# Will this change to a Trainium2 kernel pass its check?

The kernel runs 3 model parts in a row (gemma1b, dsv2, olmo1) on the 8 cores of one Trainium2 chip. It is written with Tile and Bass and kept as a source tree under src/, which a build step joins into one file. The check builds it, runs it in the instruction-level simulator with the race detector on, and compares the outputs with a reference. The source before the change passes.

## The change

~~~diff
--- a/src/common/exchange.py
+++ b/src/common/exchange.py
@@ -2,7 +2,7 @@
 from concourse.libnrt import get_dma_mask_from_physical, logical_to_physical_core_id, PhysicalAddress
 CHIP = [list(range(8))]
 class Round:
-    OPEN = 3
+    OPEN = 5
     def __init__(self, tc, into):
         self.tc, self.into, self.open = tc, into, []
     def __enter__(self):
--- a/src/dsv2/attn_out.py
+++ b/src/dsv2/attn_out.py
@@ -7,9 +7,9 @@
     a, z = (FIRST, OWN) if second else (0, FIRST)
     t = z - a
     parts, n = ((m.sums0, m.sums1), SPLIT) if second else ((m.sumsx,), TILES)
-    sq, out, root = (m.sqb, m.h2b, m.rsb) if second else (m.sqa, m.h2a, m.rsa)
-    banks, total = ((b[7], b[5]), b[6]) if second else ((b[0],), b[1])
-    uses = [*parts, m.x1, sq, root, out, m.y0a, c.ident, c.ones, c.gain, c.eps, total, *banks] + [m.hall2a, m.ha] * second
+    sq, outs, root = (m.sqb, (m.h2b0, m.h2b1), m.rsb) if second else (m.sqa, (m.h2a,), m.rsa)
+    banks, total = ((b[2], b[4]), b[5]) if second else ((b[0],), b[1])
+    uses = [*parts, m.x1, sq, root, *outs, m.y0a, c.ident, c.ones, c.gain, c.eps, total, *banks] + [m.hall2a, m.ha] * second
     with lanes.section("dsv2.attn_out", uses) as s:
         pe, act, dve = s.pe, s.act, s.dve
         s.warm()
@@ -28,8 +28,7 @@
             squared.append(act.up(norms.squares(nc, sq[:, tiles, :], m.x1[:, tiles, a:z])))
             nc.vector.wait_ge(dve.sem, x1)
             gains = norms.over_tokens(gain(c, "dsv2_g_m")[:, tiles], t)
-            sent = dve.up(nc.vector.tensor_tensor(out[:, tiles, :], m.x1[:, tiles, a:z], gains, ALU.mult))
-        s.free(dve, sent, out)
+            s.free(dve, dve.up(nc.vector.tensor_tensor(outs[i][:], m.x1[:, tiles, a:z], gains, ALU.mult)), outs[i])
         if second:
             s.free(dve, ffn_pack(nc, s, m), m.ha)
         for k in range(TILES):
--- a/src/dsv2/ffn.py
+++ b/src/dsv2/ffn.py
@@ -59,10 +59,9 @@
 def pack(nc, s, m):
     return s.dve.up(nc.vector.tensor_copy(m.ha[:].rearrange("p n (c t) -> p c n t", c=8), m.hall2a[:]))
 def pack_more(env, m):
-    for half, out in enumerate((m.hb0, m.hb1)):
-        with env.lanes.section("dsv2.pack_more", [m.hall2b, out]) as s:
-            tiles = slice(SPLIT * half, SPLIT * half + SPLIT)
-            s.dve.up(env.nc.vector.tensor_copy(out[:].rearrange("p n (c t) -> p c n t", c=8), m.hall2b[:, :, tiles, :]))
+    for arrived, out in ((m.hall2b0, m.hb0), (m.hall2b1, m.hb1)):
+        with env.lanes.section("dsv2.pack_more", [arrived, out]) as s:
+            s.dve.up(env.nc.vector.tensor_copy(out[:].rearrange("p n (c t) -> p c n t", c=8), arrived[:]))
 def lift_piece(env, m, first, last, split=0):
     nc, banks = env.nc, env.banks[:6] if split else env.banks[5 : 5 + min(3, last - first)]
     with env.lanes.section("dsv2.lift", [m.hb0, m.hb1, m.gate0, m.gate1, m.up0, m.up1, m.rootsb, m.act, m.hidb, *banks]) as s:
--- a/src/dsv2/plan.py
+++ b/src/dsv2/plan.py
@@ -46,13 +46,15 @@
     "sums1": (A + 27712, [128, 8, 8, 26], BF16),
     "x1": (A + 32480, [128, 16, 32], F32),
     "h2a": (A + 16352, [128, 16, 6], BF16),
-    "h2b": (A + 16544, [128, 16, 26], BF16),
+    "h2b0": (A + 16544, [128, 8, 26], BF16),
+    "h2b1": (A + 16960, [128, 8, 26], BF16),
     "rsa": (A + 13280, [128, 6], F32),
     "rsb": (A + 13312, [128, 26], F32),
     "rootsa": (CONST + 6112, [128, 8, 6], F32),
     "rootsb": (CONST + 2592, [128, 8, 26], F32),
     "hall2a": (A + 3328, [128, 8, 16, 6], BF16),
-    "hall2b": (A + 4864, [128, 8, 16, 26], BF16),
+    "hall2b0": (A + 4864, [128, 8, 8, 26], BF16),
+    "hall2b1": (A + 8192, [128, 8, 8, 26], BF16),
     "ha": (A + 17504, [128, 16, 48], BF16),
     "hb0": (A + 37088, [128, 8, 208], BF16),
     "hb1": (A + 40416, [128, 8, 208], BF16),
--- a/src/gemma1b/plan.py
+++ b/src/gemma1b/plan.py
@@ -65,7 +65,7 @@
     "partb": (A, [128, 8, 9, 16], BF16),
     "sumsa0": (A + 20544, [128, 8, 5, 32], BF16),
     "sumsa1": (A + 23104, [128, 8, 4, 32], BF16),
-    "sumsb": (A + 49792, [128, 8, 9, 16], BF16),
+    "sumsb": (W + 140800, [128, 8, 9, 16], BF16),
     "fold": (A + 11520, [128, 9, 32], F32),
     "fsq": (A + 12672, [128, 9, 32], BF16),
     "nat": (A + 20736, [128, 1152], BF16),
--- a/src/schedule.py
+++ b/src/schedule.py
@@ -112,7 +112,6 @@
         stream.gate()
         stream.batch(lifts[0])
         g_ffn.lift_waiting(env, g, 0, 1, 2)
-        warm.section(env, env.banks[7], 4)
         g_fold.start(env, g, 0)
         g_fold.start(env, g, 1)
         g_fold.finish(env, g, False, d.y0a)
@@ -140,7 +139,8 @@
     d_scores.run(env, d, g_ffn.lower_waiting(env, g))
 def dsv2_out(env, d, g, o):
     stream = env.stream
-    with Round(env.tc, [d.sumsx[:], d.sums0[:], d.sums1[:], d.hall2a[:], d.hall2b[:], g.sumsb[:], d.rootsa[:], d.rootsb[:]]) as r:
+    into = [d.sumsx[:], d.sums0[:], d.sums1[:], d.hall2a[:], d.hall2b0[:], d.hall2b1[:], d.rootsa[:], d.rootsb[:], g.sumsb[:]]
+    with Round(env.tc, into) as r:
         d_mix.start(env, d)
         r.scatter(0, d.partx[:])
         d_mix.products(env, d, 0)
@@ -150,12 +150,13 @@
         d_attn_out.run(env, d, False)
         r.gather(3, d.h2a[:])
         r.gather(6, d.rsa[:], "R p t -> S p R t")
+        d_attn_out.run(env, d, True)
+        r.gather(4, d.h2b0[:])
+        r.gather(5, d.h2b1[:])
+        r.gather(7, d.rsb[:], "R p t -> S p R t")
+        stream.sent(env.lanes)
         g_ffn.leave_lower(env, g)
-        r.scatter(5, g.partb[:])
-        d_attn_out.run(env, d, True)
-        r.gather(4, d.h2b[:])
-        r.gather(7, d.rsb[:], "R p t -> S p R t")
-        stream.sent(env.lanes)
+        r.scatter(8, g.partb[:])
         env.nc.scalar.preload_act_table_set(SILU)
         d_ffn.lift(env, d)
 def dsv2_ffn(env, d, g, o):
@@ -164,16 +165,9 @@
     stream.batch(*d_layer.lower_loads(env, d))
     more = o_layer.loads(env, o)
     stream.run((more["k"][:2], more["k"][2:]))
-    env.nc.scalar.preload_act_table_set(LOG_EXP)
-    warm.section(env, env.banks[7], 6)
-    g_fold.start(env, g)
     d_ffn.pack_more(env, d)
-    g_fold.finish(env, g, True, env.c.y0t)
-    env.nc.scalar.preload_act_table_set(SILU)
-    warm.section(env, env.banks[6], 4)
     d_ffn.lift_piece(env, d, 0, 3, split=SPLIT)
     d_ffn.lower(env, d)
-    g_output.rows(env, g)
 def settle(env, *last):
     env.nc.sync.clobber_nop([env.nc.sync.lower_ap(t[:]) for t in last])
 def tail(env, g, d, o, outs):
@@ -186,8 +180,7 @@
         env.stream.gate()
         more = o_layer.loads(env, o)
         env.stream.run((more["qkv"][:1], more["qkv"][1:]))
-        g_output.own(env, g, y0)
-        r.to_rank0(6, g.nat[:48, :], g_output.place(y0))
+        g_fold.start(env, g)
         d_ffn.lift_piece(env, d, 3, 6)
         nc.scalar.preload_act_table_set(LOG_EXP)
         d_fold.first(env, d)
@@ -200,8 +193,12 @@
         env.stream.run((more["v"][:2], more["v"][2:], more["wo"]))
         r.scatter(5, d.y1t[:, :, 0:6].rearrange("p (s n) t -> p s n t", s=8))
         o_scores.prepare(env, o)
+        g_fold.finish(env, g, True, env.c.y0t)
         for chunk in range(4):
             o_cache.run(env, o, chunk)
+        g_output.rows(env, g)
+        g_output.own(env, g, y0)
+        r.to_rank0(6, g.nat[:48, :], g_output.place(y0))
         d_ffn.lower_piece(env, d, 0, 4)
         o_token.run(env, o)
         d_ffn.lower_piece(env, d, 4, 9)
@@ -219,10 +216,10 @@
         r.to_rank0(7, d.nat0[:32, :], g_output.place(y1[0]))
         on_rank0(tc, lambda: d_output.store(env, y1, 0, outs[1]))
         d_fold.second(env, d, 1)
+        o_output.project(env, o)
+        r.to_rank0(9, o.y[:48, :], o_output.place(o.rows))
         d_output.rows(env, d, 1, outs[1], g_output.place)
         r.to_rank0(8, d.nat1[:32, :], g_output.place(y1[1]))
-        o_output.project(env, o)
-        r.to_rank0(9, o.y[:48, :], o_output.place(o.rows))
         o_output.store_own(env, o, outs[2])
         settle(env, d.sumsa, d.down, o.hall, o.mix, d.nat0, d.sumsb0, d.sumsb1, o.pt, o.p, o.new, o.st, o.s, o.hp, o.t, o.inv, o.vt, o.qr, o.prod,
                d.hidb, d.partb0, d.partb1, o.k0, o.k1, o.k2, o.k3, o.v0, o.v1, o.v2, o.v3, o.wq, o.wk, o.wv, *env.banks[:6])
~~~

## Review

The diff moves steps in src/schedule.py, among them g_fold.start, g_fold.finish, g_output and the scatter of g.partb. In what order do dsv2_out, dsv2_ffn and tail in src/schedule.py run their steps before the change?

~~~text
$ cat -n src/schedule.py | sed -n '138,217p'
138	        d_keys.run(env, d)
139	    env.nc.gpsimd.tensor_copy(env.c.y0t[:, :, :OWN], d.y0a[:])
140	    d_scores.run(env, d, g_ffn.lower_waiting(env, g))
141	def dsv2_out(env, d, g, o):
142	    stream = env.stream
143	    with Round(env.tc, [d.sumsx[:], d.sums0[:], d.sums1[:], d.hall2a[:], d.hall2b[:], g.sumsb[:], d.rootsa[:], d.rootsb[:]]) as r:
144	        d_mix.start(env, d)
145	        r.scatter(0, d.partx[:])
146	        d_mix.products(env, d, 0)
147	        r.scatter(1, d.part0[:])
148	        d_mix.products(env, d, 1)
149	        r.scatter(2, d.part1[:])
150	        d_attn_out.run(env, d, False)
151	        r.gather(3, d.h2a[:])
152	        r.gather(6, d.rsa[:], "R p t -> S p R t")
153	        g_ffn.leave_lower(env, g)
154	        r.scatter(5, g.partb[:])
155	        d_attn_out.run(env, d, True)
156	        r.gather(4, d.h2b[:])
157	        r.gather(7, d.rsb[:], "R p t -> S p R t")
158	        stream.sent(env.lanes)
159	        env.nc.scalar.preload_act_table_set(SILU)
160	        d_ffn.lift(env, d)
161	def dsv2_ffn(env, d, g, o):
162	    stream = env.stream
163	    stream.gate()
164	    stream.batch(*d_layer.lower_loads(env, d))
165	    more = o_layer.loads(env, o)
166	    stream.run((more["k"][:2], more["k"][2:]))
167	    env.nc.scalar.preload_act_table_set(LOG_EXP)
168	    warm.section(env, env.banks[7], 6)
169	    g_fold.start(env, g)
170	    d_ffn.pack_more(env, d)
171	    g_fold.finish(env, g, True, env.c.y0t)
172	    env.nc.scalar.preload_act_table_set(SILU)
173	    warm.section(env, env.banks[6], 4)
174	    d_ffn.lift_piece(env, d, 0, 3, split=SPLIT)
175	    d_ffn.lower(env, d)
176	    g_output.rows(env, g)
177	def settle(env, *last):
178	    env.nc.sync.clobber_nop([env.nc.sync.lower_ap(t[:]) for t in last])
179	def tail(env, g, d, o, outs):
180	    nc, tc = env.nc, env.tc
181	    y0, y1 = g_output.buffer(env), d_output.buffers(env)
182	    into = [d.sumsa[:], o.hall[:], o.mixall[:], d.sumsb0[:], d.sumsb1[:], o.res[:], y0[:], y1[0][:], y1[1][:], o.rows[:], o.roots[:]]
183	    with Round(tc, into) as r:
184	        r.scatter(0, d.parta[:])
185	        env.stream.sent(env.lanes)
186	        env.stream.gate()
187	        more = o_layer.loads(env, o)
188	        env.stream.run((more["qkv"][:1], more["qkv"][1:]))
189	        g_output.own(env, g, y0)
190	        r.to_rank0(6, g.nat[:48, :], g_output.place(y0))
191	        d_ffn.lift_piece(env, d, 3, 6)
192	        nc.scalar.preload_act_table_set(LOG_EXP)
193	        d_fold.first(env, d)
194	        o_entry.start(env, o, d.y1t)
195	        r.gather(1, o.h[:])
196	        o_entry.finish(env, o)
197	        r.gather(10, o.rs[:], "R p t -> S p R t")
198	        env.stream.sent(env.lanes)
199	        env.stream.gate()
200	        env.stream.run((more["v"][:2], more["v"][2:], more["wo"]))
201	        r.scatter(5, d.y1t[:, :, 0:6].rearrange("p (s n) t -> p s n t", s=8))
202	        o_scores.prepare(env, o)
203	        for chunk in range(4):
204	            o_cache.run(env, o, chunk)
205	        d_ffn.lower_piece(env, d, 0, 4)
206	        o_token.run(env, o)
207	        d_ffn.lower_piece(env, d, 4, 9)
208	        r.scatter(3, d.partb0[:])
209	        d_ffn.lower_piece(env, d, 9, 14, o_scores.products(env, o, each=4))
210	        o_scores.weights(env, o)
211	        d_ffn.lower_piece(env, d, 14, 16)
212	        r.scatter(4, d.partb1[:])
213	        o_scores.flip(env, o)
214	        o_mix.run(env, o)
215	        r.gather(2, o.mix[:])
216	        on_rank0(tc, lambda: g_output.store(env, y0, outs[0], after=r.last_send()))
217	        d_fold.second(env, d, 0)
~~~

The old order is shown: fold start and finish run in dsv2_ffn at 169 and 171, before tail; the change moves both into tail, behind the qkv run at 188, finish also behind the run at 200, and places sumsb at W + 140800. The diff names o_layer.loads and W. Which bytes of W do the olmo tiles of src/olmo1/plan.py take?

~~~text
$ cat -n src/olmo1/plan.py | sed -n '1,75p'
1	from src.common.arena import BF16, CONST, F32, WEIGHT as W, WORK as A
2	TABLE = {
3	    **{f"k{i}": (W + 71424 + 6144 * i, [128, 24, 128], BF16) for i in range(4)},
4	    **{f"v{i}": (W + 46848 + 6144 * i, [128, 24, 128], BF16) for i in range(4)},
5	    "wq": (W + 96000, [128, 16, 256], BF16),
6	    "wk": (W + 104192, [128, 16, 256], BF16),
7	    "wv": (W + 138752, [128, 16, 256], BF16),
8	    "wo0": (W + 112384, [128, 8, 256], BF16),
9	    "wo1": (W + 146944, [128, 8, 256], BF16),
10	    "mean": (A + 3264, [128, 6], F32),
11	    "cen": (A + 2496, [128, 16, 6], F32),
12	    "sq": (A + 20320, [128, 16, 6], BF16),
13	    "rs": (A + 20704, [128, 6], F32),
14	    "roots": (CONST + 6304, [128, 8, 6], F32),
15	    "h": (A + 20512, [128, 16, 6], BF16),
16	    "hall": (A + 13280, [128, 8, 16, 6], BF16),
17	    "hp": (A + 17504, [128, 16, 48], BF16),
18	    "qk": (A + 14816, [128, 192], BF16),
19	    "turned": (A + 15200, [128, 192], F32),
20	    "qr": (A + 15968, [128, 192], BF16),
21	    "vt": (A + 16352, [128, 96], F32),
22	    "prod": (A + 16736, [128, 96], F32),
23	    "s": (A + 17120, [128, 96], F32),
24	    "st": (A + 17504, [128, 16], F32),
25	    "p": (A + 17568, [128, 128], BF16),
26	    "inv": (A + 17824, [128, 96], F32),
27	    "ps": (A + 11520, [128, 128], BF16),
28	    "pt": (A + 11776, [128, 2, 96], BF16),
29	    "new": (A + 18528, [128, 128], F32),
30	    "t": (A + 19040, [128, 96], F32),
31	    "mix": (A + 19424, [128, 2, 48], BF16),
32	    "mixall": (A + 52256, [128, 8, 2, 48], BF16),
33	    "res": (A + 30400, [128, 8, 2, 6], BF16),
34	    "yt": (A + 30592, [128, 96], BF16),
35	    "rows": (A + 7424, [128, 1792], BF16),
36	    "y": (A + 31296, [128, 256], BF16),
37	}
~~~

Answered: wv at line 7 runs from W + 138752 for 16 * 256 * 2 = 8192 bytes to W + 146944. The new sumsb, W + 140800 for 8 * 9 * 16 * 2 = 2304 bytes to W + 143104, lies wholly inside it. Hazard one is this overlap. When does o_layer.loads, called at schedule.py 165 and 187, write wv?

~~~text
$ cat -n src/olmo1/layer.py | sed -n '1,50p'
1	from src.olmo1.config import CHUNK
2	def loads(env, m):
3	    rows = lambda name: env.ins["olmo1_" + name].rearrange("(k p) n -> p k n", p=128)
4	    cache = lambda name: env.ins["olmo1_" + name].rearrange("b h (s j) e -> (h s) b (j e)", j=2)
5	    wide = lambda t: t[:].rearrange("p (b x) e -> p b (x e)", x=2)
6	    chunks = lambda cached, tensors: [(t, cached[:, CHUNK // 2 * i : CHUNK // 2 * (i + 1), :], wide(t)) for i, t in enumerate(tensors)]
7	    wo = rows("w_o")
8	    return {
9	        "k": chunks(cache("k_past"), (m.k0, m.k1, m.k2, m.k3)),
10	        "qkv": [(m.wq, rows("w_q")), (m.wk, rows("w_k")), (m.wv, rows("w_v"))],
11	        "v": chunks(cache("v_past"), (m.v0, m.v1, m.v2, m.v3)),
12	        "wo": [(m.wo0, wo[:, 0:8, :]), (m.wo1, wo[:, 8:16, :])],
13	    }
~~~

The overlap of sumsb and wv is set, and layer.py 10 lists wv in the qkv group. The other side of hazard one is the reader of sumsb. The diff calls g_fold.start and g_fold.finish; does either read sumsb in src/gemma1b/fold.py, and on which engine?

~~~text
$ cat -n src/gemma1b/fold.py | sed -n '1,60p'
1	from src.common import ffn, norms
2	from src.common.consts import ALU, gain
3	from src.gemma1b.config import FIRST, OWN, SPLIT, TILES
4	PARTS = ((0, SPLIT), (SPLIT, TILES))
5	def _view(m, second):
6	    a, z = (FIRST, OWN) if second else (0, FIRST)
7	    return z - a, m.fsq[:, :, : z - a], m.fold[:, :, : z - a]
8	def start(env, m, part=None):
9	    nc, c, second = env.nc, env.c, part is None
10	    t, sq, yg = _view(m, second)
11	    (a, z), sums, bank = ((0, TILES), m.sumsb, env.banks[7]) if second else (PARTS[part], (m.sumsa0, m.sumsa1)[part], env.banks[7 - part])
12	    with env.lanes.section("gemma.fold", [sums, m.fold, m.fsq, c.ident, c.gain, bank]) as s:
13	        s.warm()
14	        full = ffn.fold(nc, s.pe, c.ident, bank[:, : (z - a) * t], lambda r: sums[:, r, :, :])
15	        y = bank[:, : (z - a) * t].rearrange("p (n t) -> p n t", n=z - a)
16	        nc.scalar.wait_ge(s.pe.sem, full)
17	        got = s.act.up(norms.squares(nc, sq[:, a:z, :], y))
18	        s.free(s.act, got, m.fsq)
19	        nc.vector.wait_ge(s.act.sem, got)
20	        s.dve.up(nc.vector.tensor_tensor(yg[:, a:z, :], y, norms.over_tokens(gain(c, "gemma1b_g_m2")[:, a:z], t), ALU.mult))
21	def finish(env, m, second, out):
22	    nc, c, bank = env.nc, env.c, env.banks[6 if second else 5]
23	    t, sq, yg = _view(m, second)
24	    x1 = m.x1b if second else m.x1
25	    eps2 = m.eps2[:, FIRST:] if second else m.eps2[:, :FIRST]
26	    with env.lanes.section("gemma.folded", [m.fold, m.fsq, m.rs2, m.eps2, x1, out, c.ident, c.ones, bank]) as s:
27	        s.warm()
28	        nc.tensor.matmul(bank[:, :t], c.ident[:, :], eps2, start=True, stop=False)
29	        for k in range(TILES):
30	            last = nc.tensor.matmul(bank[:, :t], c.ones[:, :], sq[:, k, :], start=False, stop=k == TILES - 1)
31	        root = norms.root(nc, s, m.rs2[:, :t], bank[:, :t], 0.0, (s.pe, s.pe.up(last)))
32	        nc.vector.wait_ge(s.act.sem, root)
33	        scaled = s.dve.up(nc.vector.tensor_tensor(yg, yg, norms.over_tiles(m.rs2[:, :t], TILES), ALU.mult))
34	        nc.vector.wait_ge(s.dve.sem, scaled)
35	        dst = out[:, :, FIRST:] if out is c.y0t else out[:]
36	        s.free(s.dve, s.dve.up(nc.vector.tensor_tensor(dst, yg, x1[:], ALU.add)), out)
37	        s.tick(s.dve)
~~~

Answered: layer.py 10 loads wv in the qkv group; fold.py 14 reads sumsb on the tensor engine, in a section with no wv among its uses. With the change that start follows the qkv run in tail. Where are the stream, the arena and the lifetimes of tiles defined: which classes and functions in src/common?

~~~text
$ grep -rnE '^(class|    def|def) |release|alloc|priority' src/common
src/common/warm.py:2:def spin(nc, c, bank, count):
src/common/warm.py:7:def section(env, bank, count):
src/common/arena.py:5:class Arena:
src/common/arena.py:6:    def __init__(self, nc, stack):
src/common/arena.py:12:    def lay(self, prefix, table):
src/common/arena.py:19:            out[name] = self.nc.alloc_sbuf_tensor_at(f"{prefix}_{name}", shape, dtype, offset=self.base + at)
src/common/arena.py:21:def half(bank):
src/common/stream.py:1:class Stream:
src/common/stream.py:4:    def __init__(self, tc):
src/common/stream.py:6:        self.sems = [tc.alloc_semaphore(f"stream{i}") for i in range(self.DEPTH)]
src/common/stream.py:7:        self.left, self.ticks, self.need = tc.alloc_semaphore("left"), 0, 0
src/common/stream.py:8:    def sent(self, lanes, pause=(), arrived=()):
src/common/stream.py:19:    def gate(self):
src/common/stream.py:21:    def batch(self, *loads, queue=None):
src/common/stream.py:33:    def _cut(self, tensor, source, *dst):
src/common/stream.py:42:    def run(self, batches):
src/common/stream.py:45:def pieces(tensor, source, cuts, dst=None):
src/common/tables.py:2:def quarter_turn(half):
src/common/tables.py:10:def positions():
src/common/order.py:2:class Engine:
src/common/order.py:3:    def __init__(self, engines, line, engine):
src/common/order.py:5:    def wait_ge(self, sem, count):
src/common/order.py:11:    def flush(self):
src/common/order.py:15:    def __getattr__(self, name):
src/common/order.py:29:class Engines:
src/common/order.py:30:    def __init__(self, nc):
src/common/order.py:34:    def __getattr__(self, name):
src/common/order.py:36:class Line:
src/common/order.py:37:    def __init__(self, section, sem):
src/common/order.py:41:    def learn(self, sem, count):
src/common/order.py:46:    def touch(self, ins, operands):
src/common/order.py:49:    def up(self, ins):
src/common/order.py:57:class Section:
src/common/order.py:58:    def __init__(self, tc, engines, name, sems, uses):
src/common/order.py:62:    def __enter__(self):
src/common/order.py:68:    def free(self, line, count, *tensors):
src/common/order.py:71:    def warm(self):
src/common/order.py:73:    def tick(self, line):
src/common/order.py:77:    def _users(self, name):
src/common/order.py:84:    def __exit__(self, *exc):
(91 lines in all)
~~~

The list shows raw SBUF tensors placed in arena.py 19, the stream in stream.py and sections in order.py, with learn, touch and free there. Offsets may overlap, so the order of the accesses matters. What makes a load of stream.run in tail wait: a gate, a semaphore, or a tile?

~~~text
$ cat -n src/common/stream.py | sed -n '1,60p'
1	class Stream:
2	    DEPTH = 8
3	    TURN = 24000
4	    def __init__(self, tc):
5	        self.tc, self.turn = tc, 0
6	        self.sems = [tc.alloc_semaphore(f"stream{i}") for i in range(self.DEPTH)]
7	        self.left, self.ticks, self.need = tc.alloc_semaphore("left"), 0, 0
8	    def sent(self, lanes, pause=(), arrived=()):
9	        pool = self.tc.nc.gpsimd
10	        if arrived:
11	            pool.keepalive_nop([pool.lower_ap(t[:]) for t in arrived])
12	        with lanes.section("sent", list(pause[:1])) as s:
13	            s.pool.up(self.tc.nc.gpsimd.nop())
14	            for t in pause:
15	                self.tc.nc.gpsimd.wait_ge(s.pool.sem, s.pool.n)
16	                s.pool.up(self.tc.nc.gpsimd.memset(t[:], 0.0))
17	            self.tc.nc.gpsimd.nop().then_inc(self.left, 1)
18	        self.ticks += 1
19	    def gate(self):
20	        self.need = self.ticks
21	    def batch(self, *loads, queue=None):
22	        queue = queue or self.tc.nc.sync
23	        sem = self.sems[self.turn % self.DEPTH]
24	        loads = [piece for load in loads for piece in self._cut(*load)]
25	        tensors = list({id(load[0]): load[0] for load in loads}.values())
26	        with self.tc.tile_critical(name=f"load{self.turn}", done={(sem, 16 * len(loads)): [t[:] for t in tensors]}):
27	            if self.need:
28	                queue.wait_ge(self.left, self.need)
29	                self.need = 0
30	            for tensor, source, *dst in loads:
31	                queue.dma_start(dst[0] if dst else tensor[:], source).then_inc(sem, 16)
32	        self.turn += 1
33	    def _cut(self, tensor, source, *dst):
34	        into = dst[0] if dst else tensor[:]
35	        if len(into.shape) < 3:
36	            return [(tensor, source, into)]
37	        rows, row = into.shape[1], 2 * into.shape[0] // 16
38	        for n in into.shape[2:]:
39	            row *= n
40	        step = max(1, self.TURN // row)
41	        return [(tensor, source[:, at : min(at + step, rows)], into[:, at : min(at + step, rows)]) for at in range(0, rows, step)]
42	    def run(self, batches):
43	        for loads in batches:
44	            self.batch(*loads)
45	def pieces(tensor, source, cuts, dst=None):
46	    dst = tensor[:] if dst is None else dst
47	    edges = [0, *cuts, source.shape[1]]
48	    return [(tensor, source[:, a:z, :], dst[:, a:z, :]) for a, z in zip(edges, edges[1:])]
~~~

Where the sumsb arrival is put is still open: the diff moves it from scatter slot 5 to 8 of Round, and it moves OPEN from 3 to 5. What does src/common/exchange.py do on receive?

~~~text
$ cat -n src/common/exchange.py | sed -n '1,80p'
1	from concourse import mybir
2	from concourse.libnrt import get_dma_mask_from_physical, logical_to_physical_core_id, PhysicalAddress
3	CHIP = [list(range(8))]
4	class Round:
5	    OPEN = 3
6	    def __init__(self, tc, into):
7	        self.tc, self.into, self.open = tc, into, []
8	    def __enter__(self):
9	        self.ctx = self.tc.collective(replica_groups=CHIP, shared_outs=self.into, sems=2 * len(self.into))
10	        self.cc = self.ctx.__enter__()
11	        return self
12	    def __exit__(self, *exc):
13	        if exc[0] is None:
14	            self._end(0)
15	        return self.ctx.__exit__(*exc)
16	    def _end(self, but):
17	        while len(self.open) > but:
18	            sem, mine = self.open.pop(0)
19	            self.cc.wait_inc(sem, self.tc.nc.gpsimd.remote_dma_broadcast_local_sem_inc, acquire_for_writing=[mine], block_collective=True)
20	    def _send(self, i, mine, **how):
21	        self._end(self.OPEN)
22	        ended = self.cc.sems[len(self.into) + i]
23	        count = self.cc.remote_dma_broadcast_einops(self.into[i], mine, remote_sem=self.cc.sems[i], local_sem=ended, **how)
24	        self.open.append((ended, mine))
25	        self.cc.wait_inc(self.cc.sems[i], count, acquire=[self.into[i]])
26	    def gather(self, i, mine, pattern="R p n t -> S p R n t"):
27	        self._send(i, mine, repeat=pattern)
28	    def scatter(self, i, mine, pattern="R p S n t -> S p R n t"):
29	        self._send(i, mine, rearrange=pattern)
30	    def last_send(self):
31	        return self.cc.last_trigger
32	    def to_rank0(self, i, mine, place):
33	        tc, cc, every = self.tc, self.cc, self.into[i]
34	        for arm in tc.SwitchCoreId(engines=[mybir.EngineType.Pool], n=128):
35	            rank = arm.logical % 8
36	            if rank:
37	                pid, rid, mask = _route(arm, 0)
38	                cc.remote_dma(place(rank), mine, remote_sem=cc.sems[i], pid=pid, routing_id=rid, dma_engine_mask=mask)
39	            else:
40	                phys = [logical_to_physical_core_id(arm.logical + r, arm.node_id_4) for r in range(8)]
41	                total = sum(get_dma_mask_from_physical(p, phys[0]).bit_count() for p in phys[1:])
42	                cc.wait_inc(cc.sems[i], total, acquire=[every])
43	def _route(arm, rank):
44	    phys = logical_to_physical_core_id(arm.logical - arm.logical % 8 + rank, arm.node_id_4)
45	    to = PhysicalAddress.from_phys(phys, node_id=arm.node_id_4)
46	    return to.pnc, to.rid, get_dma_mask_from_physical(int(arm) % 128, phys)
47	def on_rank0(tc, body):
48	    for arm in tc.SwitchCoreId(engines=[mybir.EngineType.SP], n=128):
49	        if arm.logical % 8 == 0:
50	            body()
~~~

Section and Line in src/common/order.py carry the order of the compute engines, named by the previous list. What does a Section tell Tile about its uses, so that the order of sumsb and wv can be decided?

~~~text
$ cat -n src/common/order.py | sed -n '1,80p'
1	ENGINES = {"pe": "tensor", "act": "scalar", "dve": "vector", "pool": "gpsimd"}
2	class Engine:
3	    def __init__(self, engines, line, engine):
4	        self.engines, self.line, self.engine, self.waits = engines, line, engine, []
5	    def wait_ge(self, sem, count):
6	        if self.engines.section:
7	            self.waits.append((sem, count))
8	            self.engines.section.lines[self.line].learn(sem, count)
9	        else:
10	            self.engine.wait_ge(sem, count)
11	    def flush(self):
12	        for sem, count in self.waits:
13	            self.engine.wait_ge(sem, count)
14	        self.waits = []
15	    def __getattr__(self, name):
16	        op = getattr(self.engine, name)
17	        section = self.engines.section
18	        if not section or not callable(op):
19	            return op
20	        def call(*args, **kwargs):
21	            first, self.waits = self.waits[:1], self.waits[1:]
22	            self.flush()
23	            ins = op(*args, **kwargs)
24	            for sem, count in first:
25	                ins.wait_op(sem, count, "sem-ge")
26	            section.lines[self.line].touch(ins, [*args, *kwargs.values()])
27	            return ins
28	        return call if name not in ("lower_ap", "preload_act_table_set") else op
29	class Engines:
30	    def __init__(self, nc):
31	        self.nc, self.section = nc, None
32	        for line, name in ENGINES.items():
33	            setattr(self, name, Engine(self, line, getattr(nc, name)))
34	    def __getattr__(self, name):
35	        return getattr(self.nc, name)
36	class Line:
37	    def __init__(self, section, sem):
38	        self.section, self.sem, self.n = section, sem, 0
39	        self.order, self.open, self.last = {}, [], {}
40	        self.known, self.marks = {}, [{}]
41	    def learn(self, sem, count):
42	        for line in self.section.lines.values():
43	            if line.sem is sem:
44	                seen = {**(line.marks[count] if count <= line.n else {}), line: count}
45	                self.known |= {other: max(n, self.known.get(other, 0)) for other, n in seen.items()}
46	    def touch(self, ins, operands):
47	        self.order[ins.ins.name] = at = len(self.order)
48	        self.open += [(at, x.tensor.name) for x in operands if hasattr(x, "tensor")]
49	    def up(self, ins):
50	        ins.then_inc(self.sem, 1)
51	        self.n += 1
52	        at = self.order.get(ins.ins.name, -1)
53	        self.last |= {name: self.n for i, name in self.open if i <= at}
54	        self.open = [(i, name) for i, name in self.open if i > at]
55	        self.marks.append({**self.known, self: self.n})
56	        return self.n
57	class Section:
58	    def __init__(self, tc, engines, name, sems, uses):
59	        self.tc, self.engines, self.name, self.uses, self.done = tc, engines, name, list(uses), {}
60	        self.lines = {e: Line(self, sems[e]) for e in ENGINES}
61	        self.early = set()
62	    def __enter__(self):
63	        self.pe, self.act, self.dve, self.pool = self.lines.values()
64	        self.ctx = self.tc.tile_critical(name=self.name, done=self.done)
65	        self.ctx.__enter__()
66	        self.engines.section = self
67	        return self
68	    def free(self, line, count, *tensors):
69	        self.done.setdefault((line.sem, count), []).extend(t[:] for t in tensors)
70	        self.early |= {id(t) for t in tensors}
71	    def warm(self):
72	        self.pool.up(self.tc.nc.gpsimd.nop())
73	    def tick(self, line):
74	        engine = getattr(self.engines, next(ENGINES[e] for e in ENGINES if self.lines[e] is line))
75	        engine.wait_ge(line.sem, line.n)
76	        line.up(engine.nop())
77	    def _users(self, name):
78	        users = [(line, line.last[name]) for line in self.lines.values() if name in line.last]
79	        users = users or [(line, line.n) for line in self.lines.values() if line.n]
80	        for line, n in users:
~~~

Order.py passes uses to tile_critical, while stream.py 26 to 31 loads wv after its tracked predecessors, in program order. So wv is written before the fold reads sumsb; the data is gone. Which check in lib/concourse tells a reader that its bytes now belong to another tensor, if any?

~~~text
$ grep -rnE '(class \w*(Error|Exception))|[Oo]verwritten|[Cc]lobbered|[Ss]tale|another tensor|other tensor|uninitiali[sz]ed|unwritten' lib/concourse
(library or docs, not printed)
~~~

Those lines decided nothing on re-use of bytes; line 176 of lib/concourse/timeline_sim.py has a field check_uninitialized_reads, true by default. What do the pages in docs say of raw tensors at overlapping offsets, and of a read after another tensor wrote there?

~~~text
$ grep -rnE 'overlap|alloc_sbuf_tensor_at|another tensor|uninitiali[sz]ed|unwritten|same bytes|owner' docs
(library or docs, not printed)
~~~

Line 154 of docs/trainium-docs/programming-models/02-tile.md says that Tile treats tensors that alloc_sbuf_tensor_at placed on shared bytes under different names as aliases, and orders accesses to them, outside a section's body and at its edges, like overlapping accesses to one tensor; so the sequence stays arrival, wv load, fold. Does anything in lib/concourse mark a read of an alias overwritten meanwhile?

~~~text
$ grep -rnE 'check_uninitialized|[Uu]ninit.*read|read.*[Uu]ninit|overlap.?kill|alias.*(read|overwr|clobber)|(kill|evict|invalidat).*(tensor|buffer|overlap)|last_writer|owner_of|poison' lib/concourse
(library or docs, not printed)
~~~

The alias rule of 02-tile.md line 154 is only partly seen. Does that section say how Tile treats the bytes of aliases when one is written and the other read afterwards?

~~~text
$ cat -n docs/trainium-docs/programming-models/02-tile.md | sed -n '148,164p'
(library or docs, not printed)
~~~

The rule of 02-tile.md line 154 concerns the order of accesses. No line read shows a check on overwritten aliases, so the name of the outcome is only likely. Banks 2, 4 and 5, the other moved tensors, OPEN and the late to_rank0 order stay open. Does the check report the lost sumsb?

## Verdict

1. The change puts gemma's sumsb at W + 140800, 8 * 9 * 16 * 2 = 2304 bytes, to W + 143104, and moves its fold from dsv2_ffn (schedule.py 169) into tail.
2. olmo1/plan.py 7 puts wv at W + 138752, 16 * 256 * 2 = 8192 bytes, to W + 146944. All of sumsb lies inside it.
3. Before, sumsb lay at A + 49792 and g_fold.start read it before tail loaded the qkv group.
4. Now Round in dsv2_out receives sumsb; exchange.py 25 acquires it. Tail then runs the qkv group (schedule.py 188), whose third entry is wv (layer.py 10), and after that g_fold.start. fold.py 14 reads sumsb as matmul operands.
5. stream.py 26 to 31 lists wv in done. By 02-tile.md line 154 Tile orders these aliases, placed under different names, at the edges of the sections like accesses to one tensor: arrival, wv load, fold. The waits thus fix the wrong order and preserve no data. The later read finds weights of wv, and y0 would be wrong too.
6. No race or cycle follows from this pair, since each access is ordered after the one before it.
7. Index 8 of the new list is sumsb, 4 and 5 are hall2b's halves, 7 is rootsb, so the slots match. h2b1 at 16544 + 8 * 26 * 2 = 16960, and hall2b1 at 4864 + 8 * 8 * 26 * 2 = 8192, follow their halves exactly.
8. Open: OPEN = 5, banks 2, 4 and 5, and the lifetimes of fold, x1b and nat. The greatest risk is step 5: a read of bytes that are now another tensor's.

Forecast: bad read.

## The check

~~~text
tile_stack_gemma1b_dsv2_olmo1.py: 49 modules, 2097 lines
E   concourse.bass_interp.WorkerFailure: Worker process crashed during simulation: 5 (exit code 1), 7 (exit code 1)
E   Worker 5 raised RuntimeError: Attempt to read data for sbuf tensor timed_kernel/gemma_sumsb_176 (id: 89) accessed memory that's potentially conflicting with
E     - timed_kernel/olmo_wv_260 (debug: Some(OpDebugInfo(OpDebugInfoData { op_name: None, tensorizer_id: None, filename: Some("tile_stack_gemma1b_dsv2_olmo1.py"), lineno: Some(22), bass_funcname: Some("common_arena__Arena.lay"), kernel_name: Some("test_tile_stack_gemma1b_dsv2_olmo1:timed_kernel"), 
E    [len(self.mem_ids) = 215]
E   caused by RuntimeError: in instruction I-2715: OpDebugInfo(OpDebugInfoData { op_name: None, tensorizer_id: None, filename: Some("tile_stack_gemma1b_dsv2_olmo1.py"), lineno: Some(87), bass_funcname: Some("common_order__Engine.__getattr__.<locals>.call"), kernel_name: Some("test_tile_stack_gemma1b_dsv2_olmo1:timed_kernel"), 
E   (The other workers' errors are in this exception's `raised`, and on stderr.)
1 failed
~~~

## Finding the cause

The check confirms it: a read of gemma_sumsb meets bytes written through olmo_wv. A cure needs bytes free from the arrival in dsv2_out until g_fold.start in tail, or the fold earlier. Which tensors of src/dsv2/plan.py lie in WORK or WEIGHT, where gaps may be?

~~~text
$ grep -rnE '\((A|W|W2|CONST) \+ [0-9]{5,6}|\((A|W),|range\(|^(WORK|WEIGHT|CONST)' src/dsv2/plan.py
3:    "wkv": (W + 69312, [128, 16, 576], BF16),
4:    "wq": (W + 87744, [128, 16, 384], BF16),
5:    "wqr": (W + 100032, [128, 9, 128], BF16),
6:    "lift": (W + 104128, [128, 4, 512], BF16),
7:    "wo": (W + 108224, [128, 2, 2048], BF16),
8:    "gate0": (W + 116480, [128, 5568], BF16),
9:    "gate1": (W + 127616, [128, 5568], BF16),
10:    "up0": (W, [128, 5568], BF16),
11:    "up1": (W + 11136, [128, 5568], BF16),
12:    "down": (W + 22272, [128, 6, 2048], BF16),
13:    "wtmp": (A + 39712, [128, 2, 384], F32),
15:    "yall": (W + 138752, [128, 8, 9, 32], BF16),
16:    "sqall": (W + 143360, [128, 9, 256], BF16),
17:    "rsq": (A + 53952, [128, 2], F32),
18:    "yg": (A + 25152, [128, 16, 32], BF16),
19:    "sq": (A + 15328, [128, 9, 32], BF16),
20:    "sqa": (A + 15328, [128, 16, 6], BF16),
21:    "sqb": (A + 15520, [128, 16, 26], BF16),
22:    "lv": (A + 13280, [128, 4, 256], BF16),
23:    "rs": (A + 17376, [128, 32], F32),
24:    "lat": (A + 17504, [128, 5, 32], BF16),
25:    "latg": (A + 17824, [128, 4, 32], F32),
26:    "lsq": (A + 18336, [128, 4, 32], BF16),
27:    "lrs": (A + 18592, [128, 32], F32),
28:    "mixa": (A + 18720, [128, 2, 48], BF16),
29:    "mixb": (A + 18912, [128, 2, 208], BF16),
30:    "latall": (A + 29920, [128, 8, 5, 32], BF16),
31:    "q": (A + 32480, [128, 3, 256], BF16),
32:    "kn": (A + 34016, [128, 2, 256], BF16),
33:    "kr": (A + 16352, [128, 2, 256], BF16),
34:    "v": (A + 36064, [128, 2, 256], BF16),
35:    "t": (A + 47008, [128, 2, 256], F32),
36:    "kt": (A + 20736, [128, 2, 256], F32),
37:    "sm": (W + 146944, [128, 4, 256], F32),
38:    "st": (A + 53888, [128, 16], F32),
39:    "p": (W + 138752, [128, 4, 256], BF16),
40:    "pt": (W + 144896, [128, 2, 2, 256], BF16),
41:    "partx": (A + 37088, [128, 8, 16, 6], BF16),
42:    "part0": (A + 38624, [128, 8, 8, 26], BF16),
43:    "part1": (A + 41952, [128, 8, 8, 26], BF16),
(64 lines in all)
~~~

Which gemma tensors in src/gemma1b/plan.py, which the diff names, share the WORK and WEIGHT areas with sumsb, and with which sizes?

~~~text
$ cat -n src/gemma1b/plan.py | sed -n '1,80p'
1	from src.common.arena import BF16, CONST, F32, WEIGHT as W, WORK as A
2	TABLE = {
3	    "wk0": (W, [128, 4, 256], BF16),
4	    "wk1": (W + 2048, [128, 5, 256], BF16),
5	    "wv": (W + 4608, [128, 9, 256], BF16),
6	    "wq": (W + 9216, [128, 9, 256], BF16),
7	    "wo": (W + 13824, [128, 2, 1152], BF16),
8	    "gate": (W + 22080, [128, 9, 864], BF16),
9	    "up0": (W + 37632, [128, 4, 864], BF16),
10	    "up1": (W + 44544, [128, 5, 864], BF16),
11	    "down": (W + 53184, [128, 7, 1152], BF16),
12	    "xo": (A, [128, 1152], BF16),
13	    "xt": (A + 2304, [128, 9, 48], F32),
14	    "sq": (A + 4032, [128, 9, 48], BF16),
15	    "xg": (A + 4896, [128, 9, 48], F32),
16	    "rs": (A + 49600, [128, 48], F32),
17	    "kprod": (A + 6624, [128, 4, 48], F32),
18	    "ksq": (A + 7392, [128, 2, 48], BF16),
19	    "krs": (A + 7584, [128, 48], F32),
20	    "kvo": (A + 7776, [128, 4, 48], BF16),
21	    "kvall": (A + 8160, [128, 8, 4, 48], BF16),
22	    "xgo": (A + 11232, [128, 9, 48], BF16),
23	    "xq": (W + 69312, [128, 2, 1152], BF16),
24	    "sqq": (W + 73920, [128, 9, 192], BF16),
25	    "xgq": (A + 20544, [128, 9, 192], BF16),
26	    "vt": (A + 47008, [128, 2, 384], BF16),
27	    "v": (A + 43168, [128, 3, 256], BF16),
28	    "qprod": (A + 15168, [128, 4, 192], F32),
29	    "qsq": (A + 18240, [128, 2, 192], BF16),
30	    "rq": (A + 19008, [128, 2], F32),
31	    "rs2": (A + 19072, [128, 48], F32),
32	    "pause": (W + 79744, [128, 1024], BF16),
33	    "qt": (A + 19776, [128, 2, 192], BF16),
34	    "sm": (A + 20544, [128, 2, 384], F32),
35	    "p": (A + 23616, [128, 2, 384], BF16),
36	    "qraw": (A + 25920, [128, 2, 192], F32),
37	    "kraw": (A + 27456, [128, 2, 48], F32),
38	    "pt": (A + 28224, [128, 3, 192], BF16),
39	    "st": (A + 29376, [128, 16], F32),
40	    "mix": (A + 29440, [128, 2, 192], BF16),
41	    "yhead0": (A + 15168, [128, 8, 5, 24], BF16),
42	    "yhead1": (A + 17088, [128, 8, 4, 24], BF16),
43	    "ysums0": (A + 49792, [128, 8, 5, 24], BF16),
44	    "ysums1": (A + 51712, [128, 8, 4, 24], BF16),
45	    "t": (A + 30208, [128, 9, 48], F32),
46	    "h2": (A + 31936, [128, 9, 32], BF16),
47	    "h2c": (A + 32512, [128, 9, 16], BF16),
48	    "x1": (A + 45280, [128, 9, 32], F32),
49	    "x1b": (CONST + 1920, [128, 9, 16], F32),
50	    "hall": (A + 32800, [128, 8, 9, 32], BF16),
51	    "hallc": (A + 37408, [128, 8, 9, 16], BF16),
52	    "roots": (A + 13280, [128, 8, 32], F32),
53	    "rootsc": (A + 14304, [128, 8, 16], F32),
54	    "eps2": (CONST + 2496, [128, 48], BF16),
55	    "root": (A + 14816, [128, 32], F32),
56	    "rootc": (A + 14944, [128, 16], F32),
57	    "xtg": (A + 20544, [128, 9, 48], F32),
58	    "ygg": (A + 22272, [128, 9, 48], F32),
59	    "gg": (A + 24000, [128, 9], F32),
60	    "act": (A, [128, 3, 256], F32),
61	    "hida": (A + 3072, [128, 7, 256], BF16),
62	    "hidb": (A + 52096, [128, 7, 128], BF16),
63	    "parta0": (A + 6912, [128, 8, 5, 32], BF16),
64	    "parta1": (A + 9472, [128, 8, 4, 32], BF16),
65	    "partb": (A, [128, 8, 9, 16], BF16),
66	    "sumsa0": (A + 20544, [128, 8, 5, 32], BF16),
67	    "sumsa1": (A + 23104, [128, 8, 4, 32], BF16),
68	    "sumsb": (W + 140800, [128, 8, 9, 16], BF16),
69	    "fold": (A + 11520, [128, 9, 32], F32),
70	    "fsq": (A + 12672, [128, 9, 32], BF16),
71	    "nat": (A + 20736, [128, 1152], BF16),
72	}
~~~

The plans give offsets only against WORK, WEIGHT and CONST. Where do these areas start and end in src/common/arena.py, so that a gap can be placed?

~~~text
$ cat -n src/common/arena.py | sed -n '1,30p'
1	from types import SimpleNamespace
2	from concourse import mybir
3	BF16, F32 = mybir.dt.bfloat16, mybir.dt.float32
4	CONST, WORK, WEIGHT, END = 0, 7616, 61696, 212800
5	class Arena:
6	    def __init__(self, nc, stack):
7	        self.nc = nc
8	        self.base = -(-nc.sbuf_base // 64) * 64
9	        self.slab = stack.enter_context(nc.sbuf_tensor("arena", [128, END // 4], F32, align_bytes=64))
10	        assert nc.sbuf_base - self.base >= END, (nc.sbuf_base, self.base)
11	        self.banks = [stack.enter_context(nc.psum_tensor(f"bank{i}", [128, 512], F32)) for i in range(8)]
12	    def lay(self, prefix, table):
13	        out = {}
14	        for name, (at, shape, dtype) in table.items():
15	            size = 2 if dtype == BF16 else 4
16	            for n in shape[1:]:
17	                size *= n
18	            assert at % 32 == 0 and at + size <= END, (prefix, name, at, size)
19	            out[name] = self.nc.alloc_sbuf_tensor_at(f"{prefix}_{name}", shape, dtype, offset=self.base + at)
20	        return SimpleNamespace(**out)
21	def half(bank):
22	    return bank[:, :].bitcast(BF16)
~~~

The order of the changed steps matters for a slot on shared bytes. In the changed src/schedule.py, which stream loads and sections follow the arrival of sumsb in dsv2_out, and which stand before it?

~~~text
$ cat -n src/schedule.py | sed -n '92,171p'
92	    stream = env.stream
93	    stream.gate()
94	    more = d_layer.attention_loads(env, d)
95	    stream.run((g_layer.lower_loads(env, g), [more["w_q"]], [more["w_kv"]], [more["w_lift"]], more["w_o"]))
96	    d_ffn.prepare(env, d.gate0, d.gate1, d.up0)
97	    d_keys.prepare(env, d)
98	    tensors, queries = d_layer.fold(env, d)
99	    def late(s, i):
100	        if i == 3:
101	            env.nc.scalar.preload_act_table_set(LOG_EXP)
102	        elif i > 4:
103	            queries(s, [i - 5])
104	    g_ffn.first(env, g, tensors, late)
105	def dsv2_attention(env, d, g, o):
106	    nc, tc, stream = env.nc, env.tc, env.stream
107	    lifts = d_layer.lift_loads(env, d)
108	    with Round(tc, [g.sumsa0[:], g.sumsa1[:], d.yall[:], d.latall[:]]) as r:
109	        r.scatter(0, g.parta0[:])
110	        r.scatter(1, g.parta1[:])
111	        stream.sent(env.lanes)
112	        stream.gate()
113	        stream.batch(lifts[0])
114	        g_ffn.lift_waiting(env, g, 0, 1, 2)
115	        g_fold.start(env, g, 0)
116	        g_fold.start(env, g, 1)
117	        g_fold.finish(env, g, False, d.y0a)
118	        g_ffn.lift_waiting(env, g, 3)
119	        r.gather(2, d.y0a[:])
120	        tensors, queries = d_layer.fold(env, d)
121	        d_latent.run(env, d, (tensors, lambda s: queries(s, range(FOLDED, GEMMA_TILES))))
122	        r.gather(3, d.lat[:])
123	        stream.sent(env.lanes)
124	        stream.gate()
125	        stream.run([load] for load in lifts[1:3])
126	        g_ffn.lift_waiting(env, g, 4, 5, 6)
127	        nc.scalar.preload_act_table_set(GELU)
128	        g_ffn.leave_waiting(env, g)
129	        d_ffn.prepare(env, d.up1)
130	        d_ffn.prepare_lower(env, d)
131	        stream.batch(lifts[3])
132	        nc.scalar.preload_act_table_set(LOG_EXP)
133	        d_queries.squares(env, d)
134	        d_queries.products(env, d)
135	        d_queries.turn(env, d)
136	        d_keys.rotary(env, d)
137	        d_keys.run(env, d)
138	    env.nc.gpsimd.tensor_copy(env.c.y0t[:, :, :OWN], d.y0a[:])
139	    d_scores.run(env, d, g_ffn.lower_waiting(env, g))
140	def dsv2_out(env, d, g, o):
141	    stream = env.stream
142	    into = [d.sumsx[:], d.sums0[:], d.sums1[:], d.hall2a[:], d.hall2b0[:], d.hall2b1[:], d.rootsa[:], d.rootsb[:], g.sumsb[:]]
143	    with Round(env.tc, into) as r:
144	        d_mix.start(env, d)
145	        r.scatter(0, d.partx[:])
146	        d_mix.products(env, d, 0)
147	        r.scatter(1, d.part0[:])
148	        d_mix.products(env, d, 1)
149	        r.scatter(2, d.part1[:])
150	        d_attn_out.run(env, d, False)
151	        r.gather(3, d.h2a[:])
152	        r.gather(6, d.rsa[:], "R p t -> S p R t")
153	        d_attn_out.run(env, d, True)
154	        r.gather(4, d.h2b0[:])
155	        r.gather(5, d.h2b1[:])
156	        r.gather(7, d.rsb[:], "R p t -> S p R t")
157	        stream.sent(env.lanes)
158	        g_ffn.leave_lower(env, g)
159	        r.scatter(8, g.partb[:])
160	        env.nc.scalar.preload_act_table_set(SILU)
161	        d_ffn.lift(env, d)
162	def dsv2_ffn(env, d, g, o):
163	    stream = env.stream
164	    stream.gate()
165	    stream.batch(*d_layer.lower_loads(env, d))
166	    more = o_layer.loads(env, o)
167	    stream.run((more["k"][:2], more["k"][2:]))
168	    d_ffn.pack_more(env, d)
169	    d_ffn.lift_piece(env, d, 0, 3, split=SPLIT)
170	    d_ffn.lower(env, d)
171	def settle(env, *last):
~~~

The change keeps its late start; WEIGHT is 151104 bytes long (212800 less 61696), and at W + 146944 the olmo plan has wo1, whose load in tail follows g_fold.start. dsv2's sm and sqall reach there too. Which further dsv2 tensors, past line 43, lie there or on fold, A + 11520?

~~~text
$ cat -n src/dsv2/plan.py | sed -n '43,100p'
43	    "part1": (A + 41952, [128, 8, 8, 26], BF16),
44	    "sumsx": (A + 22848, [128, 8, 16, 6], BF16),
45	    "sums0": (A + 24384, [128, 8, 8, 26], BF16),
46	    "sums1": (A + 27712, [128, 8, 8, 26], BF16),
47	    "x1": (A + 32480, [128, 16, 32], F32),
48	    "h2a": (A + 16352, [128, 16, 6], BF16),
49	    "h2b0": (A + 16544, [128, 8, 26], BF16),
50	    "h2b1": (A + 16960, [128, 8, 26], BF16),
51	    "rsa": (A + 13280, [128, 6], F32),
52	    "rsb": (A + 13312, [128, 26], F32),
53	    "rootsa": (CONST + 6112, [128, 8, 6], F32),
54	    "rootsb": (CONST + 2592, [128, 8, 26], F32),
55	    "hall2a": (A + 3328, [128, 8, 16, 6], BF16),
56	    "hall2b0": (A + 4864, [128, 8, 8, 26], BF16),
57	    "hall2b1": (A + 8192, [128, 8, 8, 26], BF16),
58	    "ha": (A + 17504, [128, 16, 48], BF16),
59	    "hb0": (A + 37088, [128, 8, 208], BF16),
60	    "hb1": (A + 40416, [128, 8, 208], BF16),
61	    "act": (A + 34560, [128, 3, 208], F32),
62	    "hida": (A + 19744, [128, 6, 48], BF16),
63	    "hidb": (A, [128, 6, 208], BF16),
64	    "parta": (A + 23232, [128, 8, 16, 6], BF16),
65	    "sumsa": (A + 24768, [128, 8, 16, 6], BF16),
66	    "partb0": (A + 37920, [128, 8, 8, 26], BF16),
67	    "partb1": (A + 41248, [128, 8, 8, 26], BF16),
68	    "sumsb0": (A + 44576, [128, 8, 8, 26], BF16),
69	    "sumsb1": (A + 47904, [128, 8, 8, 26], BF16),
70	    "y1t": (A + 51232, [128, 16, 32], BF16),
71	    "nat0": (A + 23232, [128, 1024], BF16),
72	    "nat1": (A + 20736, [128, 1024], BF16),
73	}
~~~

Users of the candidate bytes include dsv2's sm and sqall, printed in its plan. Where in src are m.sm, m.sqall, m.wo1 and the other names of that area accessed, so that their last use before the Round of dsv2_out is known?

~~~text
$ grep -rnE '\b[mdgo]\.(sm|sqall|wo1|sumsb|fold|fsq|rs2|nat|t|yall)\b|y0 =|def buffer|y0t\b' src
src/olmo1/mix.py:7:    with env.lanes.section("olmo.mix", [*values, m.pt, m.vt, m.t, m.inv, m.mix, b[4], b[5]]) as s:
src/olmo1/mix.py:19:        fresh = dve.up(nc.vector.tensor_tensor(m.t[:], m.vt[:], new, ALU.mult))
src/olmo1/mix.py:24:        t = dve.up(nc.vector.tensor_tensor(m.t[:], m.t[:], b[5][:, :PAIRS], ALU.add))
src/olmo1/mix.py:26:        s.free(dve, dve.up(nc.vector.tensor_tensor(m.mix[:].rearrange("p h t -> p (h t)"), m.t[:], m.inv[:], ALU.mult)), m.mix)
src/olmo1/output.py:6:    with lanes.section("olmo.project", [m.mixall, m.wo0, m.wo1, m.res, m.yt, m.y, c.ident, b[6], b[7]]) as s:
src/olmo1/output.py:10:                    w = (m.wo0, m.wo1)[r // 4][:, 2 * (r % 4) + h, 128 * n : 128 * n + 128]
src/olmo1/layer.py:12:        "wo": [(m.wo0, wo[:, 0:8, :]), (m.wo1, wo[:, 8:16, :])],
src/gemma1b/output.py:7:    with env.lanes.section("gemma.rows", [c.y0t, c.ident, m.nat, b[4], b[7]]) as s:
src/gemma1b/output.py:8:        leave.rows(env.nc, s, (b[4], b[7]), c.ident, lambda k: c.y0t[:, k, :], OWN, TILES, m.nat)
src/gemma1b/output.py:9:def buffer(env):
src/gemma1b/output.py:14:    env.nc.scalar.dma_start(place(every)(0), m.nat[:OWN, :])
src/gemma1b/fold.py:7:    return z - a, m.fsq[:, :, : z - a], m.fold[:, :, : z - a]
src/gemma1b/fold.py:11:    (a, z), sums, bank = ((0, TILES), m.sumsb, env.banks[7]) if second else (PARTS[part], (m.sumsa0, m.sumsa1)[part], env.banks[7 - part])
src/gemma1b/fold.py:12:    with env.lanes.section("gemma.fold", [sums, m.fold, m.fsq, c.ident, c.gain, bank]) as s:
src/gemma1b/fold.py:18:        s.free(s.act, got, m.fsq)
src/gemma1b/fold.py:26:    with env.lanes.section("gemma.folded", [m.fold, m.fsq, m.rs2, m.eps2, x1, out, c.ident, c.ones, bank]) as s:
src/gemma1b/fold.py:31:        root = norms.root(nc, s, m.rs2[:, :t], bank[:, :t], 0.0, (s.pe, s.pe.up(last)))
src/gemma1b/fold.py:33:        scaled = s.dve.up(nc.vector.tensor_tensor(yg, yg, norms.over_tiles(m.rs2[:, :t], TILES), ALU.mult))
src/gemma1b/fold.py:35:        dst = out[:, :, FIRST:] if out is c.y0t else out[:]
src/gemma1b/scores.py:6:    uses = [m.qt, m.rq, m.kvall, m.vt, m.v, m.sm, m.p, m.pt, m.st, c.mask1, c.ident, *b[:5]]
src/gemma1b/scores.py:20:        groups = [(b[g][:ROWS, :384], c.mask1[:ROWS, g, :], m.sm[:ROWS, g, :], m.p[:ROWS, g, :], m.st[:ROWS, 4 * g : 4 * g + 4], ready[g]) for g in range(2)]
src/gemma1b/attn_out.py:6:    uses = [m.ysums0, m.ysums1, c.ident, m.sq, m.xg, m.rs, m.root, m.rootc, m.eps2, m.t, m.xt, m.xtg, m.ygg, m.gg, m.x1, m.x1b, m.h2, m.h2c, c.ones, c.gain, c.eps, *b[4:8]]
src/gemma1b/attn_out.py:32:        times = lambda ap, g: nc.vector.tensor_tensor(m.t[:, :, g], ap[:, :, g], norms.over_tiles(m.rs[:, g], TILES), ALU.mult)
src/gemma1b/attn_out.py:35:            out = dve.up(nc.vector.tensor_tensor(sent[:], m.xtg[:, :, g], m.t[:, :, g], ALU.add))
src/gemma1b/attn_out.py:39:            out = dve.up(nc.vector.tensor_tensor(x1[:], m.xt[:, :, g], m.t[:, :, g], ALU.add))
src/schedule.py:108:    with Round(tc, [g.sumsa0[:], g.sumsa1[:], d.yall[:], d.latall[:]]) as r:
src/schedule.py:138:    env.nc.gpsimd.tensor_copy(env.c.y0t[:, :, :OWN], d.y0a[:])
src/schedule.py:142:    into = [d.sumsx[:], d.sums0[:], d.sums1[:], d.hall2a[:], d.hall2b0[:], d.hall2b1[:], d.rootsa[:], d.rootsb[:], g.sumsb[:]]
src/schedule.py:196:        g_fold.finish(env, g, True, env.c.y0t)
src/schedule.py:201:        r.to_rank0(6, g.nat[:48, :], g_output.place(y0))
src/schedule.py:224:        settle(env, d.sumsa, d.down, o.hall, o.mix, d.nat0, d.sumsb0, d.sumsb1, o.pt, o.p, o.new, o.st, o.s, o.hp, o.t, o.inv, o.vt, o.qr, o.prod,
src/schedule.py:227:        settle(env, d.nat1, d.y1t, o.y, o.yt, o.mixall, o.res, o.wo0, o.wo1, *env.banks[6:])
src/common/consts.py:31:    "y0t": (CONST + 6528, [128, 9, 48], BF16),
src/dsv2/queries.py:8:    with env.lanes.section("dsv2.queries", [m.yall, m.wq, m.wqr, *(b[i] for i in BANK.values())]) as s:
src/dsv2/queries.py:12:                last = nc.tensor.matmul(b[BANK[n]][:, :256], w, m.yall[:, :, k, :], start=k == 0, stop=k == G - 1)
src/dsv2/queries.py:15:    with env.lanes.section("dsv2.squares", [m.yall, m.sqall]) as s:
src/dsv2/queries.py:16:        s.dve.up(env.nc.vector.tensor_tensor(m.sqall[:].rearrange("p k (c j) -> p c k j", c=8), m.yall[:], m.yall[:], ALU.mult))
src/dsv2/queries.py:22:            last = nc.tensor.matmul(bank[:, q : q + 1], m.sqall[:, k, 128 * q : 128 * q + 128], c.weights2[:, twice : twice + 1], start=k == 0, stop=k == G - 1)
src/dsv2/queries.py:26:    uses = [m.q, m.t, m.sqall, m.rsq, c.turn32, c.cos2, c.sin2, c.weights2, c.eps, b[0], *(b[i] for i in BANK.values()), b[7]]
src/dsv2/queries.py:35:        with_cos = pool.up(nc.gpsimd.tensor_tensor(wide(m.t[:, 0, :]), wide(m.q[:, 2, :]), order(c.cos2[:]), ALU.mult))
(45 lines in all)
~~~

The tail of the changed schedule decides what writes between g_fold.start, g_fold.finish and g_output.rows. In which order do they stand, and where is the load of wo1 against the fold?

~~~text
$ cat -n src/schedule.py | sed -n '171,228p'
171	def settle(env, *last):
172	    env.nc.sync.clobber_nop([env.nc.sync.lower_ap(t[:]) for t in last])
173	def tail(env, g, d, o, outs):
174	    nc, tc = env.nc, env.tc
175	    y0, y1 = g_output.buffer(env), d_output.buffers(env)
176	    into = [d.sumsa[:], o.hall[:], o.mixall[:], d.sumsb0[:], d.sumsb1[:], o.res[:], y0[:], y1[0][:], y1[1][:], o.rows[:], o.roots[:]]
177	    with Round(tc, into) as r:
178	        r.scatter(0, d.parta[:])
179	        env.stream.sent(env.lanes)
180	        env.stream.gate()
181	        more = o_layer.loads(env, o)
182	        env.stream.run((more["qkv"][:1], more["qkv"][1:]))
183	        g_fold.start(env, g)
184	        d_ffn.lift_piece(env, d, 3, 6)
185	        nc.scalar.preload_act_table_set(LOG_EXP)
186	        d_fold.first(env, d)
187	        o_entry.start(env, o, d.y1t)
188	        r.gather(1, o.h[:])
189	        o_entry.finish(env, o)
190	        r.gather(10, o.rs[:], "R p t -> S p R t")
191	        env.stream.sent(env.lanes)
192	        env.stream.gate()
193	        env.stream.run((more["v"][:2], more["v"][2:], more["wo"]))
194	        r.scatter(5, d.y1t[:, :, 0:6].rearrange("p (s n) t -> p s n t", s=8))
195	        o_scores.prepare(env, o)
196	        g_fold.finish(env, g, True, env.c.y0t)
197	        for chunk in range(4):
198	            o_cache.run(env, o, chunk)
199	        g_output.rows(env, g)
200	        g_output.own(env, g, y0)
201	        r.to_rank0(6, g.nat[:48, :], g_output.place(y0))
202	        d_ffn.lower_piece(env, d, 0, 4)
203	        o_token.run(env, o)
204	        d_ffn.lower_piece(env, d, 4, 9)
205	        r.scatter(3, d.partb0[:])
206	        d_ffn.lower_piece(env, d, 9, 14, o_scores.products(env, o, each=4))
207	        o_scores.weights(env, o)
208	        d_ffn.lower_piece(env, d, 14, 16)
209	        r.scatter(4, d.partb1[:])
210	        o_scores.flip(env, o)
211	        o_mix.run(env, o)
212	        r.gather(2, o.mix[:])
213	        on_rank0(tc, lambda: g_output.store(env, y0, outs[0], after=r.last_send()))
214	        d_fold.second(env, d, 0)
215	        d_output.rows(env, d, 0, outs[1], g_output.place)
216	        r.to_rank0(7, d.nat0[:32, :], g_output.place(y1[0]))
217	        on_rank0(tc, lambda: d_output.store(env, y1, 0, outs[1]))
218	        d_fold.second(env, d, 1)
219	        o_output.project(env, o)
220	        r.to_rank0(9, o.y[:48, :], o_output.place(o.rows))
221	        d_output.rows(env, d, 1, outs[1], g_output.place)
222	        r.to_rank0(8, d.nat1[:32, :], g_output.place(y1[1]))
223	        o_output.store_own(env, o, outs[2])
224	        settle(env, d.sumsa, d.down, o.hall, o.mix, d.nat0, d.sumsb0, d.sumsb1, o.pt, o.p, o.new, o.st, o.s, o.hp, o.t, o.inv, o.vt, o.qr, o.prod,
225	               d.hidb, d.partb0, d.partb1, o.k0, o.k1, o.k2, o.k3, o.v0, o.v1, o.v2, o.v3, o.wq, o.wk, o.wv, *env.banks[:6])
226	        on_rank0(tc, lambda: (d_output.store(env, y1, 1, outs[1]), o_output.store(env, o, outs[2])))
227	        settle(env, d.nat1, d.y1t, o.y, o.yt, o.mixall, o.res, o.wo0, o.wo1, *env.banks[6:])
~~~

wo1 loads at schedule.py 193, after g_fold.start at 183; fold and fsq at A + 11520 meet no dsv2 tensor in the plan lines shown. The previous list was cut at 40 of 45 lines. Where does src/dsv2 use sm, and is any use in a step of dsv2_out?

~~~text
$ grep -rnE '\.sm\b|\.sqall\b|\"sm\"|m\.pt\b' src/dsv2
src/dsv2/queries.py:15:    with env.lanes.section("dsv2.squares", [m.yall, m.sqall]) as s:
src/dsv2/queries.py:16:        s.dve.up(env.nc.vector.tensor_tensor(m.sqall[:].rearrange("p k (c j) -> p c k j", c=8), m.yall[:], m.yall[:], ALU.mult))
src/dsv2/queries.py:22:            last = nc.tensor.matmul(bank[:, q : q + 1], m.sqall[:, k, 128 * q : 128 * q + 128], c.weights2[:, twice : twice + 1], start=k == 0, stop=k == G - 1)
src/dsv2/queries.py:26:    uses = [m.q, m.t, m.sqall, m.rsq, c.turn32, c.cos2, c.sin2, c.weights2, c.eps, b[0], *(b[i] for i in BANK.values()), b[7]]
src/dsv2/plan.py:37:    "sm": (W + 146944, [128, 4, 256], F32),
src/dsv2/scores.py:5:    with lanes.section("dsv2.scores", [m.q, m.rsq, m.kn, m.kr, m.sm, m.p, m.pt, m.st, m.v, c.mask2, c.ident, *b[:6], *beside[0]]) as s:
src/dsv2/scores.py:12:            groups.append((b[i][:, :256], c.mask2[:, i % 2, :], m.sm[:, i, :], m.p[:, i, :], m.st[:, 4 * i : 4 * i + 4], full))
src/dsv2/scores.py:18:                last = nc.tensor.matmul(b[h][:, :256], m.v[:, k, 128 * h : 128 * h + 128], m.pt[:, h, k, :], start=k == 0, stop=k == 1)
src/dsv2/scores.py:28:                turned.append(dve.up(nc.vector.tensor_copy(m.pt[:, h, :, :].rearrange("p k q -> p (k q)"), half(b[4 + h])[:, :512])))
~~~

The candidate bytes, W + 146944 to W + 149248, should hold no other live tensor from the arrival of sumsb to g_fold.start. Which lines anywhere in src place a tensor in WEIGHT at an offset of 138752 or more, or use WEIGHT otherwise?

~~~text
$ grep -rnE 'W \+ 1[345][0-9]{4}|WEIGHT' src
src/olmo1/plan.py:1:from src.common.arena import BF16, CONST, F32, WEIGHT as W, WORK as A
src/olmo1/plan.py:7:    "wv": (W + 138752, [128, 16, 256], BF16),
src/olmo1/plan.py:9:    "wo1": (W + 146944, [128, 8, 256], BF16),
src/gemma1b/plan.py:1:from src.common.arena import BF16, CONST, F32, WEIGHT as W, WORK as A
src/gemma1b/plan.py:68:    "sumsb": (W + 140800, [128, 8, 9, 16], BF16),
src/common/arena.py:4:CONST, WORK, WEIGHT, END = 0, 7616, 61696, 212800
src/common/setup.py:3:from src.common.arena import BF16, F32, WEIGHT, half
src/common/setup.py:7:AT = WEIGHT + 138752
src/dsv2/plan.py:1:from src.common.arena import BF16, CONST, F32, WEIGHT as W, WORK as A
src/dsv2/plan.py:15:    "yall": (W + 138752, [128, 8, 9, 32], BF16),
src/dsv2/plan.py:16:    "sqall": (W + 143360, [128, 9, 256], BF16),
src/dsv2/plan.py:37:    "sm": (W + 146944, [128, 4, 256], F32),
src/dsv2/plan.py:39:    "p": (W + 138752, [128, 4, 256], BF16),
src/dsv2/plan.py:40:    "pt": (W + 144896, [128, 2, 2, 256], BF16),
~~~

Answered: sm, pt and p are used in src/dsv2/scores.py, sqall in src/dsv2/queries.py; schedule.py calls both before dsv2_out. The second list shows wo1 as the tensor of a later load at W + 146944, and setup.py 7 builds on W + 138752, an extent not read. Does a sumsb at W + 146944 keep its bytes until g_fold.start reads them?

The message names a read of gemma_sumsb on bytes last written through olmo_wv. src/gemma1b/plan.py 68, as changed, sets sumsb at W + 140800, 8 * 9 * 16 * 2 = 2304 bytes, to W + 143104; src/olmo1/plan.py 7 sets wv from W + 138752 to W + 146944. Scatter 8 of dsv2_out (schedule.py 159) fills sumsb, the qkv run (182) loads wv over it, and g_fold.start (183) reads it. The new offset together with the fold moved behind that run set this off. At W + 146944 the 2304 bytes end at W + 149248; sm and sqall reach there before dsv2_out, and wo1 is loaded at 193, after g_fold.start.

~~~diff
--- a/src/gemma1b/plan.py
+++ b/src/gemma1b/plan.py
@@ -65,7 +65,7 @@
     "partb": (A, [128, 8, 9, 16], BF16),
     "sumsa0": (A + 20544, [128, 8, 5, 32], BF16),
     "sumsa1": (A + 23104, [128, 8, 4, 32], BF16),
-    "sumsb": (W + 140800, [128, 8, 9, 16], BF16),
+    "sumsb": (W + 146944, [128, 8, 9, 16], BF16),
     "fold": (A + 11520, [128, 9, 32], F32),
     "fsq": (A + 12672, [128, 9, 32], BF16),
     "nat": (A + 20736, [128, 1152], BF16),
~~~

The build likely accepts the kernel, and wo1's load at 193 follows g_fold.start in program order. The read of gemma_sumsb should find its own bytes and the check likely passes; the unread banks and OPEN = 5 are the remaining doubt.

~~~text
tile_stack_gemma1b_dsv2_olmo1.py: 49 modules, 2097 lines
E   concourse.bass_interp.WorkerFailure: Worker process crashed during simulation: 1 (exit code 1), 2 (exit code 1), 3 (exit code 1), 4 (exit code 1), 5 (exit code 1), 6 (exit code 1), 7 (exit code 1), 8 (exit code 1)
E   Worker 1 raised RuntimeError: Attempt to read data for sbuf tensor timed_kernel/gemma_fold_177 (id: 90) accessed memory that's potentially conflicting with
E     - timed_kernel/olmo_pt_281 (debug: Some(OpDebugInfo(OpDebugInfoData { op_name: None, tensorizer_id: None, filename: Some("tile_stack_gemma1b_dsv2_olmo1.py"), lineno: Some(22), bass_funcname: Some("common_arena__Arena.lay"), kernel_name: Some("test_tile_stack_gemma1b_dsv2_olmo1:timed_kernel"), 
E    [len(self.mem_ids) = 215]
E   caused by RuntimeError: in instruction I-2970: OpDebugInfo(OpDebugInfoData { op_name: None, tensorizer_id: None, filename: Some("tile_stack_gemma1b_dsv2_olmo1.py"), lineno: Some(87), bass_funcname: Some("common_order__Engine.__getattr__.<locals>.call"), kernel_name: Some("test_tile_stack_gemma1b_dsv2_olmo1:timed_kernel"), 
E   (The other workers' errors are in this exception's `raised`, and on stderr.)
1 failed
~~~

Answered: the sumsb read no longer fails; now gemma_fold is read where olmo_pt, A + 11776 for 2 * 96 * 2 = 384 bytes, wrote last. fold spans A + 11520 to A + 12672. Which olmo steps write pt or ps, and does one stand before g_fold.finish at 196?

~~~text
$ grep -rnE '^def |m\.(pt|ps)\b|section\(|memset' src/olmo1
src/olmo1/mix.py:4:def run(env, m):
src/olmo1/mix.py:7:    with env.lanes.section("olmo.mix", [*values, m.pt, m.vt, m.t, m.inv, m.mix, b[4], b[5]]) as s:
src/olmo1/mix.py:13:                last = nc.tensor.matmul(both(b[5][:, :PAIRS])[:, :, q], values[chunk][:, at + j, :], both(m.pt[:, j, :])[:, :, q], start=j == 0, stop=j == 1)
src/olmo1/config.py:7:def cached(pair):
src/olmo1/output.py:4:def project(env, m):
src/olmo1/output.py:6:    with lanes.section("olmo.project", [m.mixall, m.wo0, m.wo1, m.res, m.yt, m.y, c.ident, b[6], b[7]]) as s:
src/olmo1/output.py:20:def place(every):
src/olmo1/output.py:22:def store_own(env, m, out):
src/olmo1/output.py:24:def store(env, m, out):
src/olmo1/layer.py:2:def loads(env, m):
src/olmo1/cache.py:4:def run(env, m, chunk):
src/olmo1/cache.py:7:    with env.lanes.section("olmo.cache", [keys, c.ident, *b]) as s:
src/olmo1/scores.py:5:def products(env, m, each=3):
src/olmo1/scores.py:25:def weights(env, m):
src/olmo1/scores.py:27:    with env.lanes.section("olmo.weights", [m.st, m.p, m.ps, m.new, b[1], b[3]]) as s:
src/olmo1/scores.py:39:        dve.up(nc.vector.tensor_copy(m.ps[:PAIRS, HALF:], m.p[:PAIRS, :HALF]))
src/olmo1/scores.py:40:        dve.up(nc.vector.tensor_copy(m.ps[:PAIRS, :HALF], m.p[:PAIRS, HALF:]))
src/olmo1/scores.py:42:def prepare(env, m):
src/olmo1/scores.py:43:    env.nc.gpsimd.memset(m.pt[:], 0.0)
src/olmo1/scores.py:44:def flip(env, m):
src/olmo1/scores.py:46:    with env.lanes.section("olmo.flip", [m.p, m.ps, m.pt, m.new, c.ident, c.ident32, c.ones, b[2], b[4], b[6]]) as s:
src/olmo1/scores.py:49:        flopped = pe.up(nc.tensor.transpose(half(b[6])[:, :PAIRS], m.ps[:PAIRS, :], c.ident[:PAIRS, :PAIRS]))
src/olmo1/scores.py:55:            plain = dve.up(nc.vector.tensor_copy(m.pt[rows, h, cols], half(b[2])[rows, cols]))
src/olmo1/scores.py:56:            other = act.up(nc.scalar.copy(m.pt[rows, 1 - h, cols], half(b[6])[rows, cols]))
src/olmo1/scores.py:60:            last = nc.tensor.matmul(b[4][:, 128 : 128 + PAIRS], c.ones[:, :], m.pt[:, j, :], start=j == 0, stop=j == 1)
src/olmo1/token.py:4:def run(env, m):
src/olmo1/token.py:7:    with lanes.section("olmo.token", uses) as s:
src/olmo1/entry.py:4:def start(env, m, x):
src/olmo1/entry.py:6:    with env.lanes.section("olmo.centre", [x, m.mean, m.cen, m.h, m.sq, c.ones, c.gain, bank]) as s:
src/olmo1/entry.py:20:def finish(env, m):
src/olmo1/entry.py:22:    with env.lanes.section("olmo.entry", [m.sq, m.rs, c.ones, c.eps, bank]) as s:
~~~

schedule.py 195 calls o_scores.prepare, so that step is the first suspect for the write of pt. What does src/olmo1/scores.py do in prepare, and on which engine?

~~~text
$ cat -n src/olmo1/scores.py | sed -n '1,60p'
1	from concourse import mybir
2	from src.common.arena import half
3	from src.common.consts import ACT, ALU
4	from src.olmo1.config import CHUNK, HALF, PAIRS, SCALE, SEQS, cached
5	def products(env, m, each=3):
6	    nc, c, b = env.nc, env.c, env.banks
7	    keys = (m.k0, m.k1, m.k2, m.k3)
8	    def steps(s):
9	        for _ in range(12):
10	            yield
11	        nc.tensor.matmul(b[3][:PAIRS, 0:1], m.prod[:, :], c.ones32[:, :], start=True, stop=True)
12	        for pair in range(PAIRS):
13	            chunk, at = divmod(cached(pair), CHUNK)
14	            last = nc.tensor.matmul(b[0][:, pair : pair + 1], keys[chunk][:, at, :], m.qr[:, pair : pair + 1], start=True, stop=True)
15	            if pair % each == each - 1 and pair < PAIRS - 1:
16	                yield
17	        nc.vector.wait_ge(s.pe.sem, s.pe.up(last))
18	        copied = s.dve.up(nc.vector.tensor_copy(m.s[:], b[0][:, :PAIRS]))
19	        for _ in range(5):
20	            yield
21	        nc.tensor.wait_ge(s.dve.sem, copied)
22	        done = s.pe.up(nc.tensor.transpose(b[1][:PAIRS, :128], m.s[:, :], c.ident32[:, :]))
23	        s.free(s.pe, done, b[1], b[3])
24	    return (*keys, m.qr, m.s, m.prod, c.ident32, c.ones32, b[0], b[1], b[3]), steps
25	def weights(env, m):
26	    nc, b = env.nc, env.banks
27	    with env.lanes.section("olmo.weights", [m.st, m.p, m.ps, m.new, b[1], b[3]]) as s:
28	        act, dve = s.act, s.dve
29	        st = lambda i: m.st[:PAIRS, i : i + 1]
30	        a = dve.up(nc.vector.reduce_max(st(0), b[1][:PAIRS, :128], axis=mybir.AxisListType.X))
31	        nc.vector.wait_ge(dve.sem, a)
32	        a = dve.up(nc.vector.tensor_tensor(st(1), st(0), b[3][:PAIRS, 0:1], ALU.max))
33	        nc.vector.wait_ge(dve.sem, a)
34	        a = dve.up(nc.vector.tensor_scalar(st(2), st(1), -SCALE, None, ALU.mult))
35	        nc.scalar.wait_ge(dve.sem, a)
36	        act.up(nc.scalar.activation(m.p[:PAIRS, :], b[1][:PAIRS, :128], ACT.Exp, bias=st(2), scale=SCALE))
37	        e = act.up(nc.scalar.activation(st(3), b[3][:PAIRS, 0:1], ACT.Exp, bias=st(2), scale=SCALE))
38	        nc.vector.wait_ge(act.sem, e)
39	        dve.up(nc.vector.tensor_copy(m.ps[:PAIRS, HALF:], m.p[:PAIRS, :HALF]))
40	        dve.up(nc.vector.tensor_copy(m.ps[:PAIRS, :HALF], m.p[:PAIRS, HALF:]))
41	        dve.up(nc.vector.tensor_copy(m.new[:PAIRS, :], st(3).to_broadcast([PAIRS, 128])))
42	def prepare(env, m):
43	    env.nc.gpsimd.memset(m.pt[:], 0.0)
44	def flip(env, m):
45	    nc, c, b = env.nc, env.c, env.banks
46	    with env.lanes.section("olmo.flip", [m.p, m.ps, m.pt, m.new, c.ident, c.ident32, c.ones, b[2], b[4], b[6]]) as s:
47	        pe, act, dve = s.pe, s.act, s.dve
48	        flipped = pe.up(nc.tensor.transpose(half(b[2])[:, :PAIRS], m.p[:PAIRS, :], c.ident[:PAIRS, :PAIRS]))
49	        flopped = pe.up(nc.tensor.transpose(half(b[6])[:, :PAIRS], m.ps[:PAIRS, :], c.ident[:PAIRS, :PAIRS]))
50	        nc.tensor.matmul(b[4][:, :PAIRS], m.new[:PAIRS, :], c.ident32[:PAIRS, :PAIRS], start=True, stop=True)
51	        nc.vector.wait_ge(pe.sem, flipped)
52	        nc.scalar.wait_ge(pe.sem, flopped)
53	        for h in range(2):
54	            rows, cols = slice(64 * h, 64 * h + 64), slice(SEQS * h, SEQS * h + SEQS)
55	            plain = dve.up(nc.vector.tensor_copy(m.pt[rows, h, cols], half(b[2])[rows, cols]))
56	            other = act.up(nc.scalar.copy(m.pt[rows, 1 - h, cols], half(b[6])[rows, cols]))
57	        nc.tensor.wait_ge(dve.sem, plain)
58	        nc.tensor.wait_ge(act.sem, other)
59	        for j in range(2):
60	            last = nc.tensor.matmul(b[4][:, 128 : 128 + PAIRS], c.ones[:, :], m.pt[:, j, :], start=j == 0, stop=j == 1)
~~~

Answered: prepare, scores.py 42 to 43, clears pt on gpsimd, and schedule.py 195 calls it just before g_fold.finish at 196. The ps writes stand in weights, called at 207, after the finish. Does the kernel pass once finish has read fold before pt is cleared?

The message names a read of gemma_fold on bytes last written through olmo_pt. In src/gemma1b/plan.py 69 fold runs from A + 11520 for 9 * 32 * 4 = 1152 bytes to A + 12672; in src/olmo1/plan.py 28 pt runs from A + 11776 for 384 bytes to A + 12160. g_fold.start (schedule.py 183) writes fold through fold.py 20, o_scores.prepare (195) clears pt through scores.py 43, and g_fold.finish (196) reads fold at fold.py 33. The change moved finish from dsv2_ffn to the line behind prepare. With the two lines exchanged, the aliases are ordered as the fold's reads first and the clear after, still before flip at 210 fills pt; ps is written in weights at 207.

~~~diff
--- a/src/schedule.py
+++ b/src/schedule.py
@@ -192,8 +192,8 @@
         env.stream.gate()
         env.stream.run((more["v"][:2], more["v"][2:], more["wo"]))
         r.scatter(5, d.y1t[:, :, 0:6].rearrange("p (s n) t -> p s n t", s=8))
+        g_fold.finish(env, g, True, env.c.y0t)
         o_scores.prepare(env, o)
-        g_fold.finish(env, g, True, env.c.y0t)
         for chunk in range(4):
             o_cache.run(env, o, chunk)
         g_output.rows(env, g)
~~~

The conflict between gemma_fold and olmo_pt should be gone, because the clear now follows the last read of fold in program order. The outputs likely match and the check likely passes; what the earlier stops hid after this point is still unseen.

~~~text
tile_stack_gemma1b_dsv2_olmo1.py: 49 modules, 2097 lines
Relative error of output 0 in the simulator: 5.162e-03
Relative error of output 1 in the simulator: 6.758e-03
Relative error of output 2 in the simulator: 7.625e-03
1 passed
~~~

The fix was run again with one part left out at a time (lines of the changed kernel):
- src/gemma1b/plan.py:68: needed; without it: E   concourse.bass_interp.WorkerFailure: Worker process crashed during simulation: 2 (exit code 1), 5 (exit code 1), 7 (exit code 1)
- src/schedule.py:195: needed; without it: E   concourse.bass_interp.WorkerFailure: Worker process crashed during simulation: 1 (exit code 1), 2 (exit code 1), 3 (exit code 1), 4 (exit code 1), 5 (exit code 1), 6 (exit code 1), 7 (exit code 1)
- src/schedule.py:196: needed; without it: E   concourse.bass_interp.WorkerFailure: Worker process crashed during simulation: 1 (exit code 1), 2 (exit code 1), 3 (exit code 1), 4 (exit code 1), 5 (exit code 1), 6 (exit code 1), 7 (exit code 1)

## Why

The change fails on two overlaps of bytes. It places sumsb at W + 140800, inside olmo's wv, and moves g_fold.start behind the load of wv; the first run stopped at a read of gemma_sumsb that conflicts with olmo_wv. It also moves g_fold.finish behind o_scores.prepare, which clears pt, inside fold; the second run stopped at gemma_fold and olmo_pt. With sumsb at W + 146944 and finish before prepare the kernel passed, and it failed with either part left out.

The first try slipped by comparing fold with dsv2's tensors only: olmo's pt, A + 11776 to A + 12160, lies inside fold, A + 11520 to A + 12672.

In these runs the kernel failed where an olmo write on shared bytes came between the write and the read of sumsb or fold, and passed where none did.

Read before the verdict: src/schedule.py:138-217, src/olmo1/plan.py:1-75, src/olmo1/layer.py:1-50, src/gemma1b/fold.py:1-60, src/common/stream.py:1-60, src/common/exchange.py:1-80, src/common/order.py:1-80, docs/trainium-docs/programming-models/02-tile.md:148-164.
